# Will this change to a Trainium2 kernel pass its check?

The kernel runs 3 model parts in a row (loftr, wavlm, wan) on the 8 cores of one Trainium2 chip. It is written with Tile and Bass and kept as a source tree under src/, which a build step joins into one file. The check builds it, runs it in the instruction-level simulator with the race detector on, and compares the outputs with a reference. The source before the change passes.

## The change

~~~diff
--- a/src/common/attend.py
+++ b/src/common/attend.py
@@ -1,13 +1,14 @@
 from concourse import mybir
 from src.common import softmax
 BF16 = mybir.dt.bfloat16
-def weights(h, k, *, score, banks, p, pT, neg, total, turn_banks):
+def weights(h, k, *, score, banks, p, pT, neg, total, turn_banks, fill):
     nc, pe, act, dve = h.nc, h.pe, h.act, h.dve
     scored = []
     for b, bank in enumerate(banks):
         for i in range(2):
             ins = score(2 * b + i, bank[:, i * 256 : (i + 1) * 256])
         scored.append(pe.up(ins))
+    fill(3)
     done = {}
     exps = {}
     def maxima(b):
@@ -29,6 +30,8 @@
         view = bank[:, 0:384].bitcast(BF16)
         for i in range(3):
             pair = part * 3 + i
+            if pair in (2, 4):
+                fill(1)
             pe.wait(dve, ready[pair // 2])
             for rt in range(2):
                 at = (i * 2 + rt) * 128
--- a/src/schedule.py
+++ b/src/schedule.py
@@ -82,19 +82,18 @@
     wavlm.feed_forward(h, k, w)
     x.scatter(*((flat(w[f"w_parts{c}"]), flat(w[f"w_part{c}"])) for c in range(2)))
     y0.send(x, l["l_ynat"], w["w_parts1"][:, :, :, :])
-    wan.modulation(h, k, n, 1)
-    x.gather((n["n_modg1"][:, :].rearrange("p (r c) -> p r c", r=8), n["n_msend1"][:, :]))
     wan.rope_tables(h, k, n)
-    wan.keep_warm(h, k, 14)
-    with s.block(h, "stream_cq1", gate=w["w_parts1"]):
-        wan_loads.square(s, n, ins, "cq", range(1, 2))
+    wan.keep_warm(h, k, 8)
+    with s.block(h, "stream_cq3", gate=w["w_parts1"]):
+        wan_loads.square(s, n, ins, "cq", range(3, 4))
     wavlm.finish(h, k, w)
     wan.input_norm(h, k, n, w)
     x.gather((flat(n["n_ng"]), flat3(n["n_wn"])))
-    wan.spread_rest(h, n)
-    wan.keep_warm(h, k, 20)
-    with s.block(h, "stream_cq3", gate=n["n_ng"]):
-        wan_loads.square(s, n, ins, "cq", range(2, 4))
+    wan.modulation(h, k, n, 1)
+    x.gather((n["n_modg1"][:, :].rearrange("p (r c) -> p r c", r=8), n["n_msend1"][:, :]))
+    wan.keep_warm(h, k, 10)
+    with s.block(h, "stream_cq1", gate=n["n_ng"]):
+        wan_loads.square(s, n, ins, "cq", range(1, 3))
         wan_loads.square(s, n, ins, "o", range(0, 2))
     wan.queries_keys(h, k, n)
     x.gather((n["n_sg"][:, :], n["n_srow"][:, :]), pattern="R p f -> S (R p) f")
@@ -109,6 +108,7 @@
     wan.self_attention(h, k, n)
     x.scatter((flat(n["n_recv"]), flat(n["n_send"])))
     wan.keep_warm(h, k, 14)
+    wan.spread_rest(h, n)
     wan.zeros(h, n)
     wavlm.rows_out(h, k, w)
     with s.block(h, "stream_last", gate=n["n_recv"]):
--- a/src/wan/tokens.py
+++ b/src/wan/tokens.py
@@ -34,6 +34,7 @@
         h, banks=h.bank[2:4], w=quarters(t, "o"), x=mix, bias=t["n_bias"][:, 0, :], pick=k["pick64"],
         ready=[lambda: pe.wait(dve, mixB), lambda: None])
     pe.holds(*(t[f"n_wo{q}"] for q in range(4)), t["n_recv"], at=done[1])
+    filler(h, k, h.bank[5])(3)
     x2 = gated(h, t, banks=h.bank[2:4], done=done, gate=GATE1, base=lambda b: y, out="n_x2")
     counts = []
     for b in range(2):
@@ -56,6 +57,7 @@
             kk = 6 * b + i
             ins = nc.tensor.matmul(total, lhsT=k["ones"][:, :], rhs=t["n_sq"][:, kk, :], start=kk == 0, stop=kk == KT - 1)
     act.wait(pe, pe.up(ins))
+    filler(h, k, h.bank[3])(4)
     scale = norms.rsqrt(h, t["n_rs"][:, :], total, 1.0 / D, EPS, factor=math.log(SCALE))
     dve.wait(act, scale)
     rs = t["n_rs"][:, :].unsqueeze(1).unsqueeze(1).to_broadcast([128, 3, 2, N])
@@ -75,7 +77,8 @@
             )
         return ins
     done = attend.weights(
-        h, k, score=score, banks=h.bank[0:3], p=t["n_p2"], pT=t["n_pT2"], neg=t["n_neg"], total=t["n_tot"], turn_banks=h.bank[3:5]
+        h, k, score=score, banks=h.bank[0:3], p=t["n_p2"], pT=t["n_pT2"], neg=t["n_neg"], total=t["n_tot"], turn_banks=h.bank[3:5],
+        fill=filler(h, k, h.bank[7]),
     )
     for part in range(2):
         bank = h.bank[part]
--- a/src/wavlm/attend.py
+++ b/src/wavlm/attend.py
@@ -1,5 +1,6 @@
 from concourse import mybir
 from src.common import attend
+from src.common.warm import filler
 from src.wavlm.config import N
 BF16 = mybir.dt.bfloat16
 def window_attention(h, k, t):
@@ -12,6 +13,7 @@
         )
     done = attend.weights(
         h, k, score=score, banks=h.bank[0:3], p=t["w_p"], pT=t["w_pT"], neg=t["w_neg"], total=t["w_sum"], turn_banks=h.bank[3:5],
+        fill=filler(h, k, h.bank[7]),
     )
     for part in range(2):
         bank = h.bank[part]
--- a/src/wavlm/layer.py
+++ b/src/wavlm/layer.py
@@ -24,7 +24,7 @@
 def attention(h, k, t):
     with h.section("wavlm_attend"):
         attend.window_attention(h, k, t)
-        h.pe.holds(*_names(t, "kg", "qbd", "pos", "p", "vn", "pT"), k["ident"], k["flip"], *h.bank[0:5])
+        h.pe.holds(*_names(t, "kg", "qbd", "pos", "p", "vn", "pT"), k["ident"], k["flip"], *h.bank[0:5], h.bank[7])
         h.act.holds(*_names(t, "p", "pT", "neg", "sum", "mixT"), *h.bank[0:5])
         h.dve.holds(*_names(t, "p", "pT", "neg", "sum", "mixT"), *h.bank[0:5])
 def close_attention(h, k, t, src, view):
~~~

## Review

The diff moves wan.modulation, spread_rest, the gather of n_modg1 and the cq streams inside src/schedule.py. What stands around these calls?

~~~text
$ cat -n src/schedule.py | sed -n '40,119p'
40	        for rows in (y0, y1):
41	            rows.clear(s.bias, nc.sync, k["zero"])
42	    wavlm.zeros(h, k, w)
43	    x.scatter((l["l_got"][:, :], l["l_send"][:, :]), pattern=ROWS)
44	    with s.block(h, "stream_loftr_o", gate=l["l_got"]):
45	        loftr_front.later_loads(s, l, ins, ("o",))
46	    loftr.queries(h, k, l)
47	    loftr.prefix(h, k, l)
48	    x.scatter((l["l_pab"][:, :], l["l_pre"][:, :]), pattern=ROWS)
49	    loftr.inside(h, k, l)
50	    wan.mem_columns(h, k, n)
51	    with s.block(h, "stream_wavlm", gate=l["l_pab"], small=[s.late, s.bias]):
52	        loftr_front.later_loads(s, l, ins, ("mup", "mdown"))
53	        wavlm_loads.bias_loads(s.bias, nc.sync, w, ins)
54	        wavlm_loads.loads(s, w, ins, ("k", "v", "q"))
55	        wavlm_loads.small_loads(h, s.late, nc.sync, k, w, ins)
56	        wan_loads.vector_rows(h, s.late, nc.sync, k["rows2"], ins)
57	    loftr.closing(h, k, l, n)
58	    loftr.feed_forward(h, k, l)
59	    wavlm.project(h, s, k, w, l["l_y"], l["l_y"][:, :, 0:NA])
60	    window(x, w)
61	    loftr.rows_out(h, k, l)
62	    wan.keep_warm(h, k, 16)
63	    with s.block(h, "stream_raw", gate=w["w_vn"]):
64	        wavlm_loads.loads(s, w, ins, ("o",))
65	        wan_loads.mod_columns(h, s, n, ins, 0)
66	        wavlm_loads.ffn_loads(s, w, ins)
67	        wan_loads.slot_columns(h, s, n, ins)
68	    wavlm.attention(h, k, w)
69	    wavlm.vector_table(h, k, w)
70	    wan.cond(h, k, n)
71	    wan.modulation(h, k, n, 0)
72	    x.gather((n["n_modg0"][:, :].rearrange("p (r c) -> p r c", r=8), n["n_msend0"][:, :]))
73	    wavlm.close_attention(h, k, w, l["l_y"], l["l_y"][:, :, 0:NA])
74	    x.gather(*((flat(w[f"w_xg{c}"]), flat3(w[f"w_nb{c}"])) for c in range(2)))
75	    wan.spread(h, k, n)
76	    wan.fold(h, n, range(0, 6))
77	    wan.keep_warm(h, k, 14)
78	    with s.block(h, "stream_mod", gate=w["w_xg1"], small=[s.late]):
79	        wan_loads.late_small(h, s.late, nc.sync, n, ins)
80	        wan_loads.mod_columns(h, s, n, ins, 1)
81	        wan_loads.square(s, n, ins, "cq", range(0, 1))
82	    wavlm.feed_forward(h, k, w)
83	    x.scatter(*((flat(w[f"w_parts{c}"]), flat(w[f"w_part{c}"])) for c in range(2)))
84	    y0.send(x, l["l_ynat"], w["w_parts1"][:, :, :, :])
85	    wan.modulation(h, k, n, 1)
86	    x.gather((n["n_modg1"][:, :].rearrange("p (r c) -> p r c", r=8), n["n_msend1"][:, :]))
87	    wan.rope_tables(h, k, n)
88	    wan.keep_warm(h, k, 14)
89	    with s.block(h, "stream_cq1", gate=w["w_parts1"]):
90	        wan_loads.square(s, n, ins, "cq", range(1, 2))
91	    wavlm.finish(h, k, w)
92	    wan.input_norm(h, k, n, w)
93	    x.gather((flat(n["n_ng"]), flat3(n["n_wn"])))
94	    wan.spread_rest(h, n)
95	    wan.keep_warm(h, k, 20)
96	    with s.block(h, "stream_cq3", gate=n["n_ng"]):
97	        wan_loads.square(s, n, ins, "cq", range(2, 4))
98	        wan_loads.square(s, n, ins, "o", range(0, 2))
99	    wan.queries_keys(h, k, n)
100	    x.gather((n["n_sg"][:, :], n["n_srow"][:, :]), pattern="R p f -> S (R p) f")
101	    x.after(n["n_sg"][:, :])
102	    x.gather((n["n_kv2g"][:, :, :, :, :].rearrange("p r t a c -> p r (t a c)"), flat3(n["n_kvs2"][:, :, :, :].rearrange("p t a c -> p t (a c)"))),
103	             stream="quiet")
104	    wan.values_rope(h, k, n)
105	    wan.keep_warm(h, k, 6, bank=5)
106	    x.settle("quiet")
107	    with s.block(h, "stream_co", gate=n["n_sg"]):
108	        wan_loads.square(s, n, ins, "o", range(2, 4))
109	    wan.self_attention(h, k, n)
110	    x.scatter((flat(n["n_recv"]), flat(n["n_send"])))
111	    wan.keep_warm(h, k, 14)
112	    wan.zeros(h, n)
113	    wavlm.rows_out(h, k, w)
114	    with s.block(h, "stream_last", gate=n["n_recv"]):
115	        wan_loads.square(s, n, ins, "co", range(0, 4))
116	    wan.token_stages(h, k, n, w)
117	    with s.block(h, "stream_ffn"):
118	        wan_loads.feed_forward(s, n, ins)
119	    x.gather(*((flat(n[f"n_hg{c}"]), flat3(n[f"n_h3{c}"])) for c in range(4)))
~~~

schedule.py showed modulation(1) at 85, spread_rest at 94, cq 1 at 90 and cq 2, 3 at 97. The changed order loads cq 3 before modulation(1) reads its columns. Where does the wan plan place n_wcq3, n_wmod columns, n_modg1 and n_msend1?

~~~text
$ cat -n src/wan/plan.py | sed -n '1,80p'
1	from src.common.arena import BF16, F32
2	ROWS = [
3	    ("n_wmod0", [128, 12, 384], BF16, "W1", 36864),
4	    ("n_wmod1", [128, 12, 768], BF16, "W1", 46080),
5	    *((f"n_wo{q}", [128, 3, 1536], BF16, "W1", 9216 * q) for q in range(4)),
6	    *((f"n_wcq{q}", [128, 3, 1536], BF16, "W1", 36864 + 9216 * q) for q in range(4)),
7	    *((f"n_wco{q}", [128, 3, 1536], BF16, "W2", 9216 * q) for q in range(4)),
8	    ("n_wup", [128, 12, 560], BF16, "W1", 0),
9	    ("n_wdown", [112, 5, 1536], BF16, "W1", 13440),
10	    *((f"n_hg{c}", [128, 8, 3, 64], BF16, "W1", 36864 + 3072 * c) for c in range(4)),
11	    *((f"n_part{c}", [128, 8, 3, 64], BF16, "W1", 49152 + 3072 * c) for c in range(4)),
12	    *((f"n_parts{c}", [128, 8, 3, 64], BF16, "W1", 61440 + 3072 * c) for c in range(4)),
13	    ("n_raw", [128, 12, 3, 256], BF16, "W1", 0),
14	    ("n_wckv", [128, 12, 384], BF16, "WM", 18432),
15	    ("n_wf", [128, 6, 6, 128], BF16, "WF", 0),
16	    ("n_mem", [128, 2, 1536], BF16, "W2", 36864),
17	    ("n_memT", [128, 12, 256], BF16, "W2", 27648),
18	    ("n_junk", [128, 1536], BF16, "AC", 33472),
19	    ("n_junk32", [128, 2, 3, 128], F32, "W2", 30720),
20	    ("n_kvs2", [128, 2, 2, 192], BF16, "WM", 12288),
21	    ("n_kv2g", [128, 8, 2, 2, 192], BF16, "WM", 0),
22	    ("n_k2T", [128, 12, 256], BF16, "WM", 12288),
23	    ("n_modg0", [128, 24], F32, "CK", 15456),
24	    ("n_modg1", [128, 48], F32, "CK", 15552),
25	    ("n_mods", [128, 72], F32, "CK", 15744),
26	    ("n_sc", [128, 12], BF16, "CK", 16032),
27	    ("n_mod0", [128, 12], BF16, "CK", 16064),
28	    ("n_bslot", [128, 8], F32, "CK", 16096),
29	    ("n_btmp", [128, 6], F32, "CK", 16320),
30	    ("n_msend0", [128, 3], F32, "CK", 16160),
31	    ("n_msend1", [128, 6], F32, "CK", 16192),
32	    ("n_gg", [128, 12], F32, "CK", 16224),
33	    ("n_r2", [128, 2], F32, "CK", 16288),
34	    ("n_bias", [12, 4, 128], BF16, "CK", 7264),
35	    ("n_bckv", [1, 384], BF16, "CK", 5152),
36	    ("n_wn", [128, 6, 64], BF16, "AC", 29888),
37	    ("n_ng", [128, 8, 6, 64], BF16, "W2", 18432),
38	    ("n_csn", [128, 12, 64], BF16, "W1", 64512),
39	    ("n_dup", [128, 12, 128], BF16, "W2", 24576),
40	    ("n_cs", [128, 2, 768], BF16, "WM", 24576),
41	    ("n_kq", [128, 1792], BF16, "AC", 0),
42	    ("n_rot", [128, 1792], BF16, "AC", 3584),
43	    ("n_sqr", [128, 2, 512], BF16, "AC", 7168),
44	    ("n_t1", [128, 2, 512], BF16, "AC", 9216),
45	    ("n_t2", [128, 2, 512], BF16, "AC", 33472),
46	    ("n_rk", [128, 512], F32, "AC", 11264),
47	    ("n_p", [128, 3, 512], BF16, "AC", 13312),
48	    ("n_v", [128, 4, 256], BF16, "AC", 16384),
49	    ("n_pT", [128, 4, 768], BF16, "WM", 18432),
50	    ("n_srow", [1, 1024], BF16, "AC", 25280),
51	    ("n_sg", [8, 1024], BF16, "AC", 31424),
52	    ("n_neg", [128, 6], F32, "AC", 23296),
53	    ("n_tot", [128, 6], F32, "AC", 23328),
54	    ("n_rq", [128, 6], F32, "AC", 23360),
55	    ("n_send", [128, 8, 2, 64], BF16, "AC", 18432),
56	    ("n_recv", [128, 8, 2, 64], BF16, "AC", 20480),
57	    ("n_mixB", [128, 4, 64], BF16, "AC", 22784),
58	    ("n_x2", [128, 12, 64], F32, "W2", 36864),
59	    ("n_x2b", [128, 12, 64], BF16, "W2", 39936),
60	    ("n_x3", [128, 12, 64], F32, "W2", 41472),
61	    ("n_x3b", [128, 12, 64], BF16, "W2", 44544),
62	    ("n_q2p", [128, 6, 4, 64], BF16, "AC", 0),
63	    ("n_p2", [128, 6, 256], BF16, "AC", 3072),
64	    ("n_pT2", [128, 12, 128], BF16, "AC", 6144),
65	    ("n_cmix", [128, 12, 64], BF16, "AC", 9216),
66	    ("n_c", [128, 12, 64], F32, "AC", 10752),
67	    ("n_sq", [128, 12, 64], BF16, "AC", 13824),
68	    ("n_n", [128, 12, 64], BF16, "AC", 15360),
69	    *((f"n_h3{c}", [128, 3, 64], BF16, "AC", 16896 + 384 * c) for c in range(4)),
70	    ("n_rs", [128, 64], F32, "AC", 22528),
71	    ("n_hid", [112, 5, 512], BF16, "WM", 18432),
72	    ("n_y", [128, 12, 64], BF16, "AC", 0),
73	    ("n_ynat0", [64, 768], BF16, "AC", 3072),
74	    ("n_ynat1", [64, 768], BF16, "AC", 4608),
75	    ("n_yall0", [64, 8, 768], BF16, "WM", 0),
76	    ("n_yall1", [64, 8, 768], BF16, "AC", 6144),
77	]
~~~

The plan answers it: n_wmod1 covers W1 46080 to 64512 (12*768*2 = 18432 bytes), n_wcq1 and n_wcq2 lie on it, n_wcq3 starts at 64512, where n_csn lies too. n_modg1 is 15552 in CK. From the moved calls modulation and spread_rest: which memory and banks do they use?

~~~text
$ cat -n src/wan/mod.py | sed -n '1,80p'
1	from concourse import bass, mybir
2	from src.common.consts import HALF
3	from src.wan.config import B_MOD, B_SLOT, COND, GATE1, SCALE1, SCALE2, SHIFT1
4	ALU, ACT = mybir.AluOpType, mybir.ActivationFunctionType
5	def silu(h, k, t):
6	    nc, act, dve = h.nc, h.act, h.dve
7	    cond = k["vecs2"][:, COND : COND + 12]
8	    e = t["n_mods"][:, 0:12]
9	    act.wait(dve, dve.up(nc.vector.tensor_scalar(e, cond, -1.0, 80.0, ALU.mult, ALU.min)))
10	    dve.wait(act, act.up(nc.scalar.activation(e, e, ACT.Exp)))
11	    dve.then(nc.vector.tensor_scalar(e, e, 1.0, None, ALU.add))
12	    dve.then(nc.vector.reciprocal(e, e))
13	    return dve.up(nc.vector.tensor_tensor(t["n_sc"][:, :], e, cond, ALU.mult))
14	def columns(h, k, t, bank, part):
15	    nc, pe, dve = h.nc, h.pe, h.dve
16	    first, count = (0, 3) if part == 0 else (3, 6)
17	    for n in range(count):
18	        for kk in range(12):
19	            ins = nc.tensor.matmul(
20	                bank[:, n : n + 1], lhsT=t[f"n_wmod{part}"][:, kk, n * 128 : n * 128 + 128], rhs=t["n_sc"][:, kk : kk + 1],
21	                start=kk == 0, stop=kk == 11,
22	            )
23	    dve.wait(pe, pe.up(ins))
24	    b = k["vecs2"][:, B_MOD + first : B_MOD + first + count]
25	    dve.up(nc.vector.tensor_tensor(t[f"n_msend{part}"][:, :], bank[:, 0:count], b, ALU.add))
26	def spread(h, t, part):
27	    nc, dve = h.nc, h.dve
28	    g, m = t[f"n_modg{part}"], t["n_mods"]
29	    first = 0 if part == 0 else GATE1
30	    scale = SCALE1 if part == 0 else SCALE2
31	    if part == 0:
32	        nc.vector.tensor_copy(t["n_mod0"][:, :], g[:, SHIFT1 : SHIFT1 + 12])
33	    dve.then(nc.vector.tensor_copy(m[:, first : first + g.shape[1]], g[:, :]))
34	    return dve.up(nc.vector.tensor_scalar(m[:, scale : scale + 12], g[:, scale - first : scale - first + 12], 1.0, None, ALU.add))
35	def slot_bias(h, k, t, bank, ready):
36	    nc, pe, dve = h.nc, h.pe, h.dve
37	    pe.wait(dve, ready)
38	    for i in range(6):
39	        for kk in range(12):
40	            ins = nc.tensor.matmul(
41	                bank[:, i : i + 1], lhsT=t["n_raw"][:, kk, i // 2, (i % 2) * 128 : (i % 2) * 128 + 128],
42	                rhs=t["n_mod0"][:, kk : kk + 1], start=kk == 0, stop=kk == 11,
43	            )
44	    dve.wait(pe, pe.up(ins))
45	    pair = bank[:, 0:6].rearrange("p (a e) -> p a e", e=2)
46	    out = t["n_bslot"][:, 0:6].rearrange("p (a e) -> p a e", e=2)
47	    tmp = t["n_btmp"][:, 0:6].rearrange("p (a e) -> p a e", e=2)
48	    mask = [k["percore"][:, HALF + i : HALF + i + 1] for i in range(2)]
49	    for slot in range(2):
50	        ins = nc.vector.tensor_scalar(tmp[:, :, slot], pair[:, :, 0], mask[slot], None, ALU.mult)
51	    dve.then(ins)
52	    for slot in range(2):
53	        ins = nc.vector.scalar_tensor_tensor(out[:, :, slot], pair[:, :, 1], mask[1 - slot], tmp[:, :, slot], ALU.mult, ALU.add)
54	    dve.then(ins)
55	    return dve.up(nc.vector.tensor_tensor(t["n_bslot"][:, 0:6], t["n_bslot"][:, 0:6], k["vecs2"][:, B_SLOT : B_SLOT + 6], ALU.add))
56	def fold(h, t, rows):
57	    nc, act, dve = h.nc, h.act, h.dve
58	    wf = t["n_wf"][:, :, :, :].rearrange("p k (a e) c -> p k a e c", e=2)
59	    halves = [h.me(e) % 2 for e in (nc.scalar, nc.vector)]
60	    done = []
61	    for kk in rows:
62	        for slot in range(2):
63	            at = [x * 128 if slot == 0 else (1 - x) * 128 for x in halves]
64	            low = t["n_raw"][:, 6 + kk, :, bass.ds(at[0], 128)]
65	            top = t["n_raw"][:, kk, :, bass.ds(at[1], 128)]
66	            tmp = t["n_junk32"][:, slot, :, :]
67	            if len(done) > 1:
68	                act.wait(dve, done[-2])
69	            have = act.up(nc.scalar.activation(tmp, low, ACT.Copy, scale=t["n_mods"][:, SCALE1 + 6 + kk : SCALE1 + 7 + kk]))
70	            dve.wait(act, have)
71	            done.append(dve.up(nc.vector.scalar_tensor_tensor(
72	                wf[:, kk, :, slot, :], top, t["n_mods"][:, SCALE1 + kk : SCALE1 + kk + 1], tmp, ALU.mult, ALU.add)))
~~~

The diff and the plan name the tiles n_csn, n_modg1, n_msend1 and n_mods, the filler helper and the moved spread_rest. Which lines of src/ write, read and hold them?

~~~text
$ grep -rnE 'n_csn|"csn"|n_mods|modg|msend|def (filler|keep_warm|spread|spread_rest|rope_tables|input_norm|queries_keys|values_rope|self_attention|token_stages|zeros|holds|block|square)|import.*(filler|warm)|"n_wmod|_wmod|GATE1|n_gg' src
src/wan/tokens.py:4:from src.common.warm import filler
src/wan/tokens.py:6:from src.wan.config import D, EPS, GATE1, KT, N, SCALE, SCALE2, SHIFT2
src/wan/tokens.py:19:            t[out][:, cols, :], tiles(bank), t["n_mods"][:, gate + 6 * b : gate + 6 * b + 6].unsqueeze(2).to_broadcast([128, 6, N]), ALU.mult))
src/wan/tokens.py:37:    x2 = gated(h, t, banks=h.bank[2:4], done=done, gate=GATE1, base=lambda b: y, out="n_x2")
src/wan/tokens.py:117:        h, x=t["n_n"], out=None, gain=t["n_mods"][:, SCALE2 : SCALE2 + 12], bias=t["n_mods"][:, SHIFT2 : SHIFT2 + 12], kt=KT,
src/wan/config.py:10:SHIFT1, SCALE1, GATE1, SHIFT2, SCALE2, GATE2 = (12 * i for i in range(6))
src/wan/layer.py:3:from src.common.warm import warm
src/wan/layer.py:11:        h.act.holds(t["n_mods"], k["vecs2"])
src/wan/layer.py:17:        h.dve.holds(t[f"n_msend{part}"], k["vecs2"], h.bank[7])
src/wan/layer.py:18:def keep_warm(h, k, count, bank=7):
src/wan/layer.py:28:def spread(h, k, t):
src/wan/layer.py:32:        h.dve.holds(*_names(t, "mod0", "modg0", "mods", "bslot", "btmp"), k["vecs2"], k["percore"], h.bank[5])
src/wan/layer.py:33:def spread_rest(h, t):
src/wan/layer.py:36:        h.dve.holds(*_names(t, "modg1", "mods"))
src/wan/layer.py:42:def rope_tables(h, k, t):
src/wan/layer.py:47:        h.dve.holds(*_names(t, "csn", "dup", "cs"), h.bank[4])
src/wan/layer.py:48:def input_norm(h, k, t, w):
src/wan/layer.py:54:def queries_keys(h, k, t):
src/wan/layer.py:60:def values_rope(h, k, t):
src/wan/layer.py:71:def self_attention(h, k, t):
src/wan/layer.py:78:def zeros(h, t):
src/wan/layer.py:82:def token_stages(h, k, t, w):
src/wan/close.py:6:def input_norm(h, k, t, w, ready):
src/wan/crosskv.py:45:    nc.vector.tensor_tensor(t["n_gg"][:, :], vecs[:, G_CQ : G_CQ + 12], vecs[:, G_CK : G_CK + 12], ALU.mult)
src/wan/crosskv.py:70:            out, src, g = t["n_k2T"][:, head, :], view[:, i * 256 : i * 256 + 256], t["n_gg"][:, head : head + 1]
src/wan/rope.py:7:    dup = dve.up(nc.vector.tensor_copy(out, t["n_csn"][:, :, :].unsqueeze(3).to_broadcast([128, 12, 64, 2])))
src/wan/plan.py:3:    ("n_wmod0", [128, 12, 384], BF16, "W1", 36864),
src/wan/plan.py:4:    ("n_wmod1", [128, 12, 768], BF16, "W1", 46080),
src/wan/plan.py:23:    ("n_modg0", [128, 24], F32, "CK", 15456),
src/wan/plan.py:24:    ("n_modg1", [128, 48], F32, "CK", 15552),
src/wan/plan.py:25:    ("n_mods", [128, 72], F32, "CK", 15744),
src/wan/plan.py:30:    ("n_msend0", [128, 3], F32, "CK", 16160),
src/wan/plan.py:31:    ("n_msend1", [128, 6], F32, "CK", 16192),
src/wan/plan.py:32:    ("n_gg", [128, 12], F32, "CK", 16224),
src/wan/plan.py:38:    ("n_csn", [128, 12, 64], BF16, "W1", 64512),
src/wan/mod.py:3:from src.wan.config import B_MOD, B_SLOT, COND, GATE1, SCALE1, SCALE2, SHIFT1
src/wan/mod.py:8:    e = t["n_mods"][:, 0:12]
src/wan/mod.py:20:                bank[:, n : n + 1], lhsT=t[f"n_wmod{part}"][:, kk, n * 128 : n * 128 + 128], rhs=t["n_sc"][:, kk : kk + 1],
src/wan/mod.py:25:    dve.up(nc.vector.tensor_tensor(t[f"n_msend{part}"][:, :], bank[:, 0:count], b, ALU.add))
src/wan/mod.py:26:def spread(h, t, part):
(60 lines in all)
~~~

mod.py reads n_wmod1 and n_sc on pe and writes a bank and n_msend1; spread writes n_mods from GATE1 on. The grep found n_csn read in rope.py:7 and the part-1 columns of n_mods read in tokens.py:19 and 117. Which banks and tiles do the sections of wan/layer.py hold, in particular spread_rest, modulation, keep_warm and rope_tables?

~~~text
$ cat -n src/wan/layer.py | sed -n '1,80p'
1	from src.common import ffn
2	from src.common.lanes import GELU
3	from src.common.warm import warm
4	from src.wan import close, crosskv, mod, qkv, rope, selfatt, tokens
5	from src.wan.config import B_UP, KA, KB, KT, QA, QB, UP_ROWS, UP_TILES
6	def _names(t, *ns):
7	    return [t["n_" + n] for n in ns]
8	def cond(h, k, t):
9	    with h.section("wan_cond"):
10	        mod.silu(h, k, t)
11	        h.act.holds(t["n_mods"], k["vecs2"])
12	        h.dve.holds(*_names(t, "sc", "mods"), k["vecs2"])
13	def modulation(h, k, t, part):
14	    with h.section(f"wan_mod{part}"):
15	        mod.columns(h, k, t, h.bank[7], part)
16	        h.pe.holds(*_names(t, f"wmod{part}", "sc"), h.bank[7])
17	        h.dve.holds(t[f"n_msend{part}"], k["vecs2"], h.bank[7])
18	def keep_warm(h, k, count, bank=7):
19	    with h.section("warm"):
20	        warm(h, k, h.bank[bank], count)
21	        h.pe.holds(k["ident"], h.bank[bank])
22	def mem_columns(h, k, t):
23	    with h.section("wan_mem"):
24	        crosskv.turn_mem(h, k, t, h.bank[0:3])
25	        h.pe.holds(*_names(t, "mem", "memT"), k["ident"], *h.bank[0:3])
26	        h.act.holds(t["n_memT"], h.bank[1])
27	        h.dve.holds(t["n_memT"], h.bank[0], h.bank[2])
28	def spread(h, k, t):
29	    with h.section("wan_spread"):
30	        mod.slot_bias(h, k, t, h.bank[5], mod.spread(h, t, 0))
31	        h.pe.holds(*_names(t, "raw", "mod0"), h.bank[5])
32	        h.dve.holds(*_names(t, "mod0", "modg0", "mods", "bslot", "btmp"), k["vecs2"], k["percore"], h.bank[5])
33	def spread_rest(h, t):
34	    with h.section("wan_spread_rest"):
35	        mod.spread(h, t, 1)
36	        h.dve.holds(*_names(t, "modg1", "mods"))
37	def fold(h, t, rows):
38	    with h.section("wan_fold"):
39	        mod.fold(h, t, rows)
40	        h.act.holds(*_names(t, "raw", "mods", "junk32"))
41	        h.dve.holds(*_names(t, "raw", "mods", "wf", "junk32"))
42	def rope_tables(h, k, t):
43	    with h.section("wan_tables"):
44	        rope.tables(h, k, t, h.bank[4:6])
45	        h.pe.holds(t["n_dup"], k["ident"], *h.bank[4:6])
46	        h.act.holds(t["n_cs"], h.bank[5])
47	        h.dve.holds(*_names(t, "csn", "dup", "cs"), h.bank[4])
48	def input_norm(h, k, t, w):
49	    with h.section("wan_input"):
50	        close.input_norm(h, k, t, w, lambda i: None)
51	        h.pe.holds(w["w_y"], w["w_sq"], k["ones"], *h.bank[6:8])
52	        h.act.holds(w["w_c"], w["w_sq"], w["w_rs"], h.bank[7])
53	        h.dve.holds(w["w_y"], w["w_c"], w["w_rs"], t["n_wn"], *h.bank[6:8])
54	def queries_keys(h, k, t):
55	    with h.section("wan_qk"):
56	        qkv.project(h, k, t)
57	        h.pe.holds(*_names(t, "ng", "wf", "sqr"), k["cols"], *h.bank[0:6])
58	        h.act.holds(*_names(t, "sqr", "bslot"), *h.bank[0:6])
59	        h.dve.holds(*_names(t, "kq", "bslot"), k["vecs2"], *h.bank[0:6])
60	def values_rope(h, k, t):
61	    with h.section("wan_rope"):
62	        done = []
63	        for i, slot in enumerate((KA, KB, QA, QB)):
64	            done.append(rope.rotate(
65	                h, k, t, at=qkv.AT[slot], n=qkv.WIDTH[slot], bank=h.bank[i], buffer=i % 2, free=done[i - 2] if i > 1 else 0,
66	                table=512 if slot == QB else 0))
67	        qkv.values(h, t)
68	        h.pe.holds(*_names(t, "ng", "wf", "kq"), k["swap"], *h.bank[0:4], *h.bank[6:8])
69	        h.act.holds(t["n_v"], *h.bank[6:8])
70	        h.dve.holds(*_names(t, "v", "kq", "cs", "t1", "t2", "rot"), *h.bank[0:4], *h.bank[6:8])
71	def self_attention(h, k, t):
72	    with h.section("wan_selfatt"):
73	        keys, rq = selfatt.scales(h, k, t)
74	        selfatt.attention(h, k, t, keys, rq)
75	        h.pe.holds(*_names(t, "sg", "rot", "p", "v", "pT"), k["ones"], k["ident"], *h.bank)
76	        h.act.holds(*_names(t, "rk", "rq", "p", "neg", "tot", "pT", "send", "bslot"), *h.bank)
77	        h.dve.holds(*_names(t, "rk", "rq", "rot", "p", "neg", "tot", "pT", "send", "bslot"), k["percore"], *h.bank)
78	def zeros(h, t):
79	    with h.section("wan_zeros"):
80	        h.pool.up(h.nc.gpsimd.memset(t["n_q2p"][:, :, 1:3, :], 0.0))
~~~

The diff adds filler to src/wan/tokens.py at banks 5, 3 and 7. At those three places, which banks are live, and what orders the reads of bank 3 before the filler writes it?

~~~text
$ cat -n src/wan/tokens.py | sed -n '1,80p'
1	import math
2	from concourse import mybir
3	from src.common import attend, matmul, norms
4	from src.common.warm import filler
5	from src.wan.crosskv import pieces
6	from src.wan.config import D, EPS, GATE1, KT, N, SCALE, SCALE2, SHIFT2
7	ALU, ACT = mybir.AluOpType, mybir.ActivationFunctionType
8	def tiles(bank, n=N):
9	    return bank[:, 0 : 6 * n].rearrange("p (k n) -> p k n", n=n)
10	def quarters(t, name):
11	    return lambda k: t[f"n_w{name}{k // 3}"][:, k % 3, :]
12	def gated(h, t, *, banks, done, gate, base, out, at=0):
13	    nc, dve = h.nc, h.dve
14	    counts = []
15	    for b, bank in enumerate(banks):
16	        cols = slice(at + 6 * b, at + 6 * b + 6)
17	        dve.wait(h.pe, done[b])
18	        dve.then(nc.vector.tensor_tensor(
19	            t[out][:, cols, :], tiles(bank), t["n_mods"][:, gate + 6 * b : gate + 6 * b + 6].unsqueeze(2).to_broadcast([128, 6, N]), ALU.mult))
20	        counts.append(dve.up(nc.vector.tensor_tensor(t[out][:, cols, :], t[out][:, cols, :], base(b), ALU.add)))
21	    return counts
22	def halves(wait, counts):
23	    return [lambda c=c: wait(c) for c in counts]
24	def output(h, k, t, y, meanwhile):
25	    nc, pe, act, dve = h.nc, h.pe, h.act, h.dve
26	    recv = t["n_recv"]
27	    pairs = recv[:, :, :, :].rearrange("p (j e) a n -> p j e a n", e=2)
28	    mixB = dve.up(nc.vector.tensor_tensor(t["n_mixB"][:, :, :], pairs[:, :, 0, 1, :], pairs[:, :, 1, 1, :], ALU.add))
29	    meanwhile()
30	    def mix(head):
31	        j, i = divmod(head, 3)
32	        return t["n_mixB"][:, j, :] if i == 1 else recv[:, 2 * j + i // 2, 0, :]
33	    done = matmul.square(
34	        h, banks=h.bank[2:4], w=quarters(t, "o"), x=mix, bias=t["n_bias"][:, 0, :], pick=k["pick64"],
35	        ready=[lambda: pe.wait(dve, mixB), lambda: None])
36	    pe.holds(*(t[f"n_wo{q}"] for q in range(4)), t["n_recv"], at=done[1])
37	    x2 = gated(h, t, banks=h.bank[2:4], done=done, gate=GATE1, base=lambda b: y, out="n_x2")
38	    counts = []
39	    for b in range(2):
40	        act.wait(dve, x2[b])
41	        counts.append(act.up(nc.scalar.copy(t["n_x2b"][:, 6 * b : 6 * b + 6, :], t["n_x2"][:, 6 * b : 6 * b + 6, :])))
42	    return counts
43	def queries(h, k, t, x2b):
44	    nc, pe, act, dve = h.nc, h.pe, h.act, h.dve
45	    banks = h.bank[5:7]
46	    done = matmul.square(
47	        h, banks=banks, w=quarters(t, "cq"), x=t["n_x2b"], bias=t["n_bias"][:, 1, :], pick=k["pick64"],
48	        ready=halves(lambda c: pe.wait(act, c), x2b))
49	    pe.holds(*(t[f"n_wcq{q}"] for q in range(4)), at=done[1])
50	    total = h.bank[7][:, 0:N]
51	    for b, bank in enumerate(banks):
52	        act.wait(pe, done[b])
53	        sq = act.up(nc.scalar.activation(t["n_sq"][:, 6 * b : 6 * b + 6, :], tiles(bank), ACT.Square))
54	        pe.wait(act, sq)
55	        for i in range(6):
56	            kk = 6 * b + i
57	            ins = nc.tensor.matmul(total, lhsT=k["ones"][:, :], rhs=t["n_sq"][:, kk, :], start=kk == 0, stop=kk == KT - 1)
58	    act.wait(pe, pe.up(ins))
59	    scale = norms.rsqrt(h, t["n_rs"][:, :], total, 1.0 / D, EPS, factor=math.log(SCALE))
60	    dve.wait(act, scale)
61	    rs = t["n_rs"][:, :].unsqueeze(1).unsqueeze(1).to_broadcast([128, 3, 2, N])
62	    for b, bank in enumerate(banks):
63	        out = t["n_q2p"][:, 3 * b : 3 * b + 3, 0:4:3, :]
64	        ins = nc.vector.tensor_tensor(out, bank[:, 0:384].rearrange("p (a e n) -> p a e n", e=2, n=N), rs, ALU.mult)
65	    return dve.up(ins)
66	def cross(h, k, t, q):
67	    have = []
68	    nc, pe, act, dve = h.nc, h.pe, h.act, h.dve
69	    pe.wait(dve, q)
70	    def score(pair, out):
71	        for hh in range(2):
72	            ins = nc.tensor.matmul(
73	                out, lhsT=t["n_q2p"][:, pair, 2 * hh : 2 * hh + 2, :], rhs=t["n_k2T"][:, 2 * pair + hh, :],
74	                start=hh == 0, stop=hh == 1, skip_group_check=True,
75	            )
76	        return ins
77	    done = attend.weights(
78	        h, k, score=score, banks=h.bank[0:3], p=t["n_p2"], pT=t["n_pT2"], neg=t["n_neg"], total=t["n_tot"], turn_banks=h.bank[3:5]
79	    )
80	    for part in range(2):
~~~

The diff calls filler from src/common/warm, and keep_warm (src/wan/layer.py:18) calls warm from the same file. What do the lines of that file do, and does filler signal or wait?

~~~text
$ grep -rnE '.*' src/common/warm.py
1:def warm(h, k, bank, count):
2:    rhs = k["ident"][:, :].unsqueeze(1).to_broadcast([128, 4, 128])
3:    for _ in range(count):
4:        ins = h.nc.tensor.matmul(bank[:, :], lhsT=k["ident"][:, :], rhs=rhs, start=True, stop=True)
5:    return h.pe.up(ins)
6:def filler(h, k, bank):
7:    def fill(count):
8:        if count:
9:            warm(h, k, bank, count)
10:    return fill
~~~

tokens.py and warm.py show bank 7 (rsqrt, line 59) ordered by dve.wait at 60 and pe.wait at 69, and bank 3 (line 18) by x2b through 40 and 48. Bank 5 in output stays open. n_wcq3 now loads before finish: which tiles lie in W1 and in CK beside it and beside n_modg1?

~~~text
$ grep -rnE '"(W1|CK)",|"(W1|CK)":|def (holds|section|gather|scatter|settle|after|block|square|_?open|_?free|claim|take)\b' src
src/wan/plan.py:3:    ("n_wmod0", [128, 12, 384], BF16, "W1", 36864),
src/wan/plan.py:4:    ("n_wmod1", [128, 12, 768], BF16, "W1", 46080),
src/wan/plan.py:5:    *((f"n_wo{q}", [128, 3, 1536], BF16, "W1", 9216 * q) for q in range(4)),
src/wan/plan.py:6:    *((f"n_wcq{q}", [128, 3, 1536], BF16, "W1", 36864 + 9216 * q) for q in range(4)),
src/wan/plan.py:8:    ("n_wup", [128, 12, 560], BF16, "W1", 0),
src/wan/plan.py:9:    ("n_wdown", [112, 5, 1536], BF16, "W1", 13440),
src/wan/plan.py:10:    *((f"n_hg{c}", [128, 8, 3, 64], BF16, "W1", 36864 + 3072 * c) for c in range(4)),
src/wan/plan.py:11:    *((f"n_part{c}", [128, 8, 3, 64], BF16, "W1", 49152 + 3072 * c) for c in range(4)),
src/wan/plan.py:12:    *((f"n_parts{c}", [128, 8, 3, 64], BF16, "W1", 61440 + 3072 * c) for c in range(4)),
src/wan/plan.py:13:    ("n_raw", [128, 12, 3, 256], BF16, "W1", 0),
src/wan/plan.py:23:    ("n_modg0", [128, 24], F32, "CK", 15456),
src/wan/plan.py:24:    ("n_modg1", [128, 48], F32, "CK", 15552),
src/wan/plan.py:25:    ("n_mods", [128, 72], F32, "CK", 15744),
src/wan/plan.py:26:    ("n_sc", [128, 12], BF16, "CK", 16032),
src/wan/plan.py:27:    ("n_mod0", [128, 12], BF16, "CK", 16064),
src/wan/plan.py:28:    ("n_bslot", [128, 8], F32, "CK", 16096),
src/wan/plan.py:29:    ("n_btmp", [128, 6], F32, "CK", 16320),
src/wan/plan.py:30:    ("n_msend0", [128, 3], F32, "CK", 16160),
src/wan/plan.py:31:    ("n_msend1", [128, 6], F32, "CK", 16192),
src/wan/plan.py:32:    ("n_gg", [128, 12], F32, "CK", 16224),
src/wan/plan.py:33:    ("n_r2", [128, 2], F32, "CK", 16288),
src/wan/plan.py:34:    ("n_bias", [12, 4, 128], BF16, "CK", 7264),
src/wan/plan.py:35:    ("n_bckv", [1, 384], BF16, "CK", 5152),
src/wan/plan.py:38:    ("n_csn", [128, 12, 64], BF16, "W1", 64512),
src/wan/loads.py:48:def square(s, t, ins, name, parts):
src/wavlm/plan.py:9:    ("w_bias", [6, 5, 128], BF16, "CK", 10336),
src/wavlm/plan.py:10:    ("w_bv", [1, 768], BF16, "CK", 11616),
src/wavlm/plan.py:11:    ("w_mixT", [128, 6, 64], BF16, "CK", 13152),
src/wavlm/plan.py:12:    ("w_vs", [64, 768], BF16, "CK", 13920),
src/common/stream.py:11:    def block(self, h, name, gate=None, small=()):
src/common/lanes.py:16:    def holds(self, *tensors, at=None):
src/common/lanes.py:37:    def section(self, name, extra=()):
src/common/consts.py:9:    ("ident", [128, 128], BF16, "CK", 0),
src/common/consts.py:10:    ("flip", [128, 128], BF16, "CK", 256),
src/common/consts.py:11:    ("swap", [128, 128], BF16, "CK", 512),
src/common/consts.py:12:    ("ones", [128, 128], BF16, "CK", 768),
src/common/consts.py:13:    ("causal", [80, 80], BF16, "CK", 1024),
src/common/consts.py:14:    ("pick80", [12, 12, 80], BF16, "CK", 1184),
src/common/consts.py:15:    ("pick64", [12, 12, 64], BF16, "CK", 3104),
src/common/consts.py:16:    ("earlier", [128, 128], BF16, "CK", 4640),
(59 lines in all)
~~~

wan/layer.py was printed up to line 80, so token_stages is unread. tokens.py line 29 runs meanwhile() before the projection at 33-35 and the bank 5 filler. Who holds bank 5 there?

~~~text
$ cat -n src/wan/layer.py | sed -n '78,135p'
78	def zeros(h, t):
79	    with h.section("wan_zeros"):
80	        h.pool.up(h.nc.gpsimd.memset(t["n_q2p"][:, :, 1:3, :], 0.0))
81	        h.pool.holds(t["n_q2p"])
82	def token_stages(h, k, t, w):
83	    with h.section("wan_tokens"):
84	        x2b = tokens.output(h, k, t, w["w_y"][:, :, :], lambda: crosskv.normal_keys(h, k, t))
85	        crosskv.turn_keys(h, k, t, [h.bank[i] for i in (0, 1, 4)])
86	        q = tokens.queries(h, k, t, x2b)
87	        cmix = tokens.cross(h, k, t, q)
88	        x3b = tokens.cross_output(h, k, t, cmix)
89	        tokens.second_norm(h, k, t, x3b)
90	        h.table(GELU)
91	        h.pe.holds(*_names(t, "mixB", "bias", "x2b", "sq", "q2p", "k2T", "p2", "pT2", "kv2g", "cmix", "wco0", "wco1", "wco2", "wco3", "x3b"))
92	        h.pe.holds(k["pick64"], k["ones"], k["ident"], *h.bank)
93	        h.act.holds(*_names(t, "x2", "x2b", "sq", "rs", "p2", "neg", "tot", "pT2", "cmix", "x3", "x3b", "c", "n", "mods", "kv2g", "junk", "r2", "gg", "k2T"), *h.bank)
94	        h.dve.holds(*_names(t, "mixB", "x2", "mods", "q2p", "rs", "neg", "tot", "p2", "pT2", "cmix", "x3", "c", "n", "kv2g", "gg", "r2", "k2T"), w["w_y"], k["vecs2"], *h.bank)
95	def feed_forward(h, k, t):
96	    with h.section("wan_ffn"):
97	        bias = k["vecs2"][:, B_UP : B_UP + 5]
98	        x = _names(t, *(f"hg{c}" for c in range(4)))
99	        have = ffn.up(h, x=x, w=t["n_wup"], bias=bias, hid=t["n_hid"], tiles=UP_TILES, rows=UP_ROWS, banks=h.bank)
100	        h.pool.wait(h.act, have[0])
101	        for b in range(2):
102	            ins = h.nc.gpsimd.memset(t[f"n_yall{b}"][:, :, :], 0.0)
103	        h.pool.up(ins)
104	        h.pool.holds(*_names(t, "yall0", "yall1"))
105	        part = _names(t, *(f"part{c}" for c in range(4)))
106	        ffn.down(h, hid=t["n_hid"], w=t["n_wdown"], part=part, tiles=UP_TILES, rows=UP_ROWS, banks=h.bank, have=have, reuse=UP_TILES)
107	        h.pe.holds(*x, *_names(t, "wup", "wdown", "hid"), *h.bank)
108	        h.act.holds(t["n_hid"], k["vecs2"], *h.bank)
109	        h.dve.holds(*h.bank)
110	def finish(h, k, t):
111	    with h.section("wan_finish"):
112	        close.finish(h, k, t)
113	        h.pe.holds(*_names(t, "parts0", "parts1", "parts2", "parts3", "bias", "y"), k["pick64"], k["ident"], *h.bank[0:4])
114	        h.act.holds(*_names(t, "x2", "y"), *h.bank[0:4])
115	        h.dve.holds(*_names(t, "x2", "x3", "mods"), *h.bank[0:4])
~~~

token_stages holds every bank on pe, act and dve at its end, but what guards bank 5 at its start is not shown; no W1 tile of wavlm was printed, and the list was cut at 40 of 59. The grep named lanes.py lines 16 and 37: what do holds and section record, and do they guard overlaid tiles by memory or by name?

~~~text
$ cat -n src/common/lanes.py | sed -n '1,80p'
1	from contextlib import contextmanager
2	LN_EXP, GELU = "natural_log_exp_and_others", "gelu_apprx_tanh_and_others"
3	class Lane:
4	    def __init__(self, tc, engine, name):
5	        self.e, self.sem, self.n, self.held = engine, tc.alloc_semaphore(name), 0, []
6	    def up(self, ins, by=1):
7	        ins.then_inc(self.sem, by)
8	        self.n += by
9	        return self.n
10	    def then(self, ins):
11	        self.wait(self, self.up(ins))
12	        return self.n
13	    def wait(self, lane, count):
14	        if count:
15	            self.e.wait_ge(lane.sem, count)
16	    def holds(self, *tensors, at=None):
17	        self.held.append((at, [t[:] for t in tensors]))
18	class Hands:
19	    def __init__(self, tc):
20	        self.tc, self.nc = tc, tc.nc
21	        nc = tc.nc
22	        self.pe, self.act, self.dve, self.pool = (
23	            Lane(tc, e, n) for e, n in ((nc.tensor, "pe"), (nc.scalar, "act"), (nc.vector, "dve"), (nc.gpsimd, "pool"))
24	        )
25	        self.sp = Lane(tc, nc.sync, "sp")
26	        self.lanes = [self.pe, self.act, self.dve, self.pool, self.sp]
27	        self._me = {}
28	        self.bank = [nc.alloc_psum_tensor(f"bank{i}", [128, 512]) for i in range(8)]
29	    def me(self, engine):
30	        key = str(engine.engine)
31	        if key not in self._me:
32	            self._me[key] = engine.partition_id()
33	        return self._me[key]
34	    def table(self, name):
35	        self.nc.scalar.preload_act_table_set(name)
36	    @contextmanager
37	    def section(self, name, extra=()):
38	        done = {}
39	        lanes = [*self.lanes, *extra]
40	        for lane in lanes:
41	            lane.n, lane.held = 0, []
42	        with self.tc.tile_critical(name=name, done=done):
43	            yield
44	            for lane in lanes:
45	                assert lane.n or not lane.held, f"{name}: {lane.sem} holds tensors but never counts"
46	                if lane.n:
47	                    done[(lane.sem, lane.n)] = []
48	                for at, tensors in lane.held:
49	                    done.setdefault((lane.sem, at or lane.n), []).extend(tensors)
~~~

lanes.py shows that section hands tile_critical the held memory slices with each count, and resets the counts, so filler increments only raise later counts. From the moved cq blocks: how does stream.py order its DMAs, its gate and its semaphores, and could cq 3 before cq 1 and 2 meet a wrong count or an order by name?

~~~text
$ cat -n src/common/stream.py | sed -n '1,60p'
1	from contextlib import contextmanager
2	from src.common.lanes import Lane
3	RING = 16
4	class Stream:
5	    def __init__(self, tc):
6	        self.tc = tc
7	        self.ring = [Lane(tc, tc.nc.sync, f"ring{i}") for i in range(RING)]
8	        self.turn = 0
9	        self.at = {}
10	    @contextmanager
11	    def block(self, h, name, gate=None, small=()):
12	        with h.section(name, [*self.ring, *small]):
13	            if gate is not None:
14	                sp = self.tc.nc.sync
15	                h.sp.up(sp.keepalive_nop([sp.lower_ap(gate[:])]))
16	                h.sp.holds(gate)
17	            yield
18	    def load(self, dst, src, holds, engine=None):
19	        lane = self.ring[self.turn % RING]
20	        self.turn += 1
21	        engine = engine or self.tc.nc.sync
22	        if lane.n:
23	            engine.wait_ge(lane.sem, lane.n)
24	        lane.up(engine.dma_start(out=dst, in_=src), 16)
25	        lane.holds(holds, at=lane.n)
26	        return lane, lane.n
27	    def tiles(self, key, dst, w, ks=None):
28	        src = weight_view(w)
29	        for i, k in enumerate(range(src.shape[1]) if ks is None else ks):
30	            self.at[(*key, k)] = self.load(dst[:, k if ks is None else i, :], src[:, k, :], dst)
31	def weight_view(w):
32	    return w.rearrange("(k p) n -> p k n", p=128)
~~~

stream.py counts per ring lane inside one block and each load holds its tile, so the cq order enters no count. Exchange order is open: the n_modg1 gather now follows the n_ng gather instead of preceding it. Which lines define gather, scatter, after and settle?

~~~text
$ grep -rnE 'def (gather|scatter|settle|after|send|_[a-z]+)\(self|collective|remote|barrier|peer|critical|quiet|stream *==|stream=|self\.(sem|sems|turn|last|done|recv|sent|count|parity|free)[^a-z]|lower_ap' src/common
src/common/stream.py:8:        self.turn = 0
src/common/stream.py:15:                h.sp.up(sp.keepalive_nop([sp.lower_ap(gate[:])]))
src/common/stream.py:19:        lane = self.ring[self.turn % RING]
src/common/stream.py:20:        self.turn += 1
src/common/lanes.py:5:        self.e, self.sem, self.n, self.held = engine, tc.alloc_semaphore(name), 0, []
src/common/lanes.py:7:        ins.then_inc(self.sem, by)
src/common/lanes.py:42:        with self.tc.tile_critical(name=name, done=done):
src/common/root.py:10:    def send(self, x, src, after):
src/common/direct.py:19:                cc.remote_dma(dst, src, remote_sem=got, local_sem=sent, pid=pa.pnc, routing_id=pa.rid, dma_engine_mask=mask)
src/common/direct.py:22:            cc.wait_inc(sent, count, acquire_for_writing=[src for _, src in parcels(rank)], block_collective=True)
src/common/direct.py:24:            cc.wait_entry_barrier(synchronizes=outs)
src/common/exchange.py:9:        self.tc, self.last, self.open, self.taken, self.turn = tc, None, {}, 0, 0
src/common/exchange.py:13:    def settle(self, stream):
src/common/exchange.py:16:            cc.wait_inc(slot, count, acquire_for_writing=sources, block_collective=True)
src/common/exchange.py:17:    def _take(self, slots, stream):
src/common/exchange.py:22:    def _sends(self, pairs, stream=None, **how):
src/common/exchange.py:25:            stream = self.turn % STREAMS
src/common/exchange.py:26:            self.turn += 1
src/common/exchange.py:28:            if self.last is not None:
src/common/exchange.py:29:                stack.enter_context(tc.issue_after(self.last))
src/common/exchange.py:32:            cc = stack.enter_context(tc.collective(replica_groups=ALL, shared_outs=outs, sems=len(pairs) + 1, stream=stream))
src/common/exchange.py:35:                cc.remote_dma_broadcast_einops(dst, src, remote_sem=got, local_sem=sent, **how)
src/common/exchange.py:40:            own = tc.nc.gpsimd.remote_dma_broadcast_local_sem_inc * len(pairs)
src/common/exchange.py:42:            self.last = cc.last_trigger.ins
src/common/exchange.py:43:    def gather(self, *pairs, pattern=GATHER, stream=None):
src/common/exchange.py:44:        self._sends(pairs, stream=stream, repeat=pattern)
src/common/exchange.py:45:    def scatter(self, *pairs, pattern=SCATTER):
src/common/exchange.py:47:    def after(self, arrived):
src/common/exchange.py:49:        with self.tc.issue_after(self.last):
src/common/exchange.py:50:            gate = pool.keepalive_nop([pool.lower_ap(arrived)])
src/common/exchange.py:51:        self.last = gate.ins
src/common/exchange.py:55:            if self.last is not None:
src/common/exchange.py:56:                stack.enter_context(tc.issue_after(self.last))
src/common/exchange.py:58:            cc = stack.enter_context(tc.collective(
src/common/exchange.py:59:                replica_groups=ALL, shared_outs=outs, sems=len(outs) + 1, stream=stream, alternate_barrier_sems=True))
~~~

The grep showed that a send at exchange.py:28-29 is chained by issue_after(self.last) once self.last is set, and that self.last is updated at 42, so the swapped gathers keep one trigger order; it did not show the barrier or when stream semaphores are reused. That stays open. Does the check of the changed kernel bear out a pass?

## Verdict

1. The change moves modulation(1) and its gather behind the n_ng gather, spread_rest behind the n_recv scatter, loads cq 3 early and cq 1, 2 late, and adds warm matmuls.
2. Weights: n_wmod1 covers W1 46080 to 64512 (12*768*2 = 18432). n_wcq3 starts at 64512, so its early load misses n_wmod1. n_wcq1 and n_wcq2 lie on it, but load after modulation(1), as before the change, whose pe.holds names wmod1 (layer.py:16). n_csn shares 64512; rope_tables reads it before the cq3 block and dve.holds names it (line 47).
3. n_mods: columns from GATE1 on are read in tokens.py:19 and 117, after the moved spread_rest; it holds modg1 and mods.
4. Bank 3: the read at tokens.py:18-20 precedes x2b, which pe awaits at 48. Bank 7 in cross: rsqrt at 59 reaches pe through 60 and 69. Bank 7 in window_attention: pe now holds it. Bank 5 in output: token_stages holds all banks; its entry order by Tile is likely, not read.
5. Counts: Lane.up returns running counts and section resets them (lanes.py:41), so fillers shift no earlier wait.
6. Open: the body of attend.weights, the rest of the W1 and CK lists, and the late first reader of n_modg1 against stream semaphore reuse in exchange.py. Triggers stay chained (28-42). Weighed as the largest risk, a cycle or semaphore reuse is possible but likely handled by Tile. The kernel likely passes.

Forecast: passes.

## The check

~~~text
tile_stack_loftr_wavlm_wan.py: 40 modules, 2064 lines
Relative error of output 0 in the simulator: 3.018e-03
Relative error of output 1 in the simulator: 8.437e-03
Relative error of output 2 in the simulator: 8.076e-03
1 passed
~~~

## What the pass rests on

The check passed with relative errors 3.018e-03, 8.437e-03 and 8.076e-03, so a pass was right, though it does not say which protection carried it. The printed plan puts n_wcq3 clear of n_wmod1 and n_wcq1 on top of it. What does the check report when cq 1 takes the place of cq 3 in the early block, ahead of modulation(1)?

The choice of cq 3 for the block before modulation(1) guards n_wmod1. n_wmod1 covers W1 46080 to 64512 (12*768*2 = 18432), n_wcq3 starts at 64512, and n_wcq1 covers 46080 to 55296 (3*1536*2 = 9216). With cq 1 in the early block and cq 2 and 3 in the later one, the weights of n_wcq1 land on n_wmod1 before mod.columns reads it at mod.py:20. Tile likely orders that read after the overwrite, following the schedule, so the matmuls read bytes last written through n_wcq1. All four cq parts are still loaded once.

~~~diff
--- a/src/schedule.py
+++ b/src/schedule.py
@@ -85,7 +85,7 @@
     wan.rope_tables(h, k, n)
     wan.keep_warm(h, k, 8)
     with s.block(h, "stream_cq3", gate=w["w_parts1"]):
-        wan_loads.square(s, n, ins, "cq", range(3, 4))
+        wan_loads.square(s, n, ins, "cq", range(1, 2))
     wavlm.finish(h, k, w)
     wan.input_norm(h, k, n, w)
     x.gather((flat(n["n_ng"]), flat3(n["n_wn"])))
@@ -93,7 +93,7 @@
     x.gather((n["n_modg1"][:, :].rearrange("p (r c) -> p r c", r=8), n["n_msend1"][:, :]))
     wan.keep_warm(h, k, 10)
     with s.block(h, "stream_cq1", gate=n["n_ng"]):
-        wan_loads.square(s, n, ins, "cq", range(1, 3))
+        wan_loads.square(s, n, ins, "cq", range(2, 4))
         wan_loads.square(s, n, ins, "o", range(0, 2))
     wan.queries_keys(h, k, n)
     x.gather((n["n_sg"][:, :], n["n_srow"][:, :]), pattern="R p f -> S (R p) f")
~~~

Bad read: the simulator should stop in the section wan_mod1 at the matmul of src/wan/mod.py:20, where n_wmod1 is read while its bytes were last written through n_wcq1. No race and no deadlock should be reported.

~~~text
tile_stack_loftr_wavlm_wan.py: 40 modules, 2064 lines
E   concourse.bass_interp.WorkerFailure: Worker process crashed during simulation: 1 (exit code 1), 2 (exit code 1), 3 (exit code 1), 4 (exit code 1), 5 (exit code 1), 6 (exit code 1), 7 (exit code 1), 8 (exit code 1)
E   Worker 1 raised RuntimeError: Attempt to read data for sbuf tensor timed_kernel/n_wmod1_185 (id: 98) accessed memory that's potentially conflicting with
E     - timed_kernel/n_wcq1_191 (debug: Some(OpDebugInfo(OpDebugInfoData { op_name: None, tensorizer_id: None, filename: Some("tile_stack_loftr_wavlm_wan.py"), lineno: Some(25), bass_funcname: Some("common_arena__Arena.place"), kernel_name: Some("test_tile_stack_loftr_wavlm_wan:timed_kernel"), 
E    [len(self.mem_ids) = 191]
E   caused by RuntimeError: in instruction I-3757: OpDebugInfo(OpDebugInfoData { op_name: None, tensorizer_id: None, filename: Some("tile_stack_loftr_wavlm_wan.py"), lineno: Some(1154), bass_funcname: Some("wan_mod__columns"), kernel_name: Some("test_tile_stack_loftr_wavlm_wan:timed_kernel"), 
E   (The other workers' errors are in this exception's `raised`, and on stderr.)
1 failed
~~~

## Why

In src/wan/plan.py, n_wmod1 covers W1 bytes 46080 to 64512; n_wcq1 and n_wcq2 lie inside that range and n_wcq3 starts at its end. The changed src/schedule.py loads cq 3 ahead of the call of wan.modulation for part 1, whose mod.columns reads n_wmod1, and cq 1 and 2 behind it; that version passed. With cq 1 early and cq 2 and 3 late, the simulator stopped in mod.columns, where the read of n_wmod1 met memory potentially conflicting with n_wcq1. The runs do not isolate the fillers, the swapped gathers or the later spread_rest. In the source before the change and in the version that passed, the loads of cq 1 and 2, which share bytes with n_wmod1, stood after that call; the version with cq 1 ahead of it failed.

Read before the verdict: src/schedule.py:40-119, src/wan/plan.py:1-80, src/wan/mod.py:1-80, src/wan/layer.py:1-80, src/wan/tokens.py:1-80, src/wan/layer.py:78-135, src/common/lanes.py:1-80, src/common/stream.py:1-60.
